# Will this change to a Trainium2 kernel pass its check?

The kernel runs 3 model parts in a row (ast, sdxl, stablelm) on the 8 cores of one Trainium2 chip. It is written with Tile and Bass and kept as a source tree under src/, which a build step joins into one file. The check builds it, runs it in the instruction-level simulator with the race detector on, and compares the outputs with a reference. The source before the change passes.

## The change

~~~diff
--- a/src/ast/attention.py
+++ b/src/ast/attention.py
@@ -3,14 +3,12 @@
 from src.common.mlp import Norm, share
 from src.common.qkv import GROUPS, Split, kqv
 from src.common.residual import project
-def qkv(k, p, i, x, filler, after_share=None):
+def qkv(k, p, i, x, filler, after_own=lambda: None):
     cols = p.cols
     g, b = (lambda c, key=key: p.early.get((key, i), c) for key in ("g_a", "b_a"))
     share(k, p, Norm(EPS, g, b, NORM_BANKS, GROUPS), x, filler, buffer=p.hTq)
-    if after_share:
-        after_share()
     k.warm(1, k.arena.banks[5])
-    kqv(k, p, Split(f"ast{i}", HEADS, CHUNKS, bias=lambda b: cols.by_layer("b_kq", i, b)))
+    kqv(k, p, Split(f"ast{i}", HEADS, CHUNKS, bias=lambda b: cols.by_layer("b_kq", i, b)), after_own)
 def out(k, p, i):
     nc = k.nc
     k.dve.wait(nc.vector, p.x_mark)
--- a/src/ast/layer.py
+++ b/src/ast/layer.py
@@ -25,7 +25,7 @@
         else:
             qkv(k, p, i, x, lambda: (memory.turn(k, sdxl), k.warm(5, k.arena.banks[5])))
         v_bias = lambda u, i=i: p.cols.by_layer("b_v", i, u)[:HEAD]
-        attend(k, p, HEADS, window=(28, 31)[i], v_bias=v_bias)
+        attend(k, p, HEADS, window=31, v_bias=v_bias)
         out(k, p, i)
         if i == 1:
             sdxl.load_wide(k, ("b_o",))
--- a/src/ast/mlp.py
+++ b/src/ast/mlp.py
@@ -51,7 +51,7 @@
     for j in range(2):
         k.stream.release(f"ast{i}_down{j}", m)
     tally, mark = p.got["sum"]
-    k.stream.window(8, (tally, mark))
+    k.stream.window((11, 8)[i], (tally, mark))
     tally.wait(nc.tensor, mark)
     for (_, _, at, cols), bank in zip(PIECES, banks):
         part = slice(at, at + cols)
--- a/src/ast/plan.py
+++ b/src/ast/plan.py
@@ -62,5 +62,5 @@
         first = [Side("x", lambda: k.side("x", self.x_in[:], k.ins["ast_x"][:, :]), 1536)]
         w = weights(k)
         wide = [Side(f"ast_wide{i}{key}", lambda i=i, key=key: self.load_wide(k, i, (key,)), 1536) for i in range(LAYERS) for key in WIDE_KEYS]
-        return first + w[0:3] + wide[0:2] + w[3:7] + memory + w[7:10] + wide[2:4] + w[10:]
+        return first + w[0:3] + wide[0:2] + w[3:9] + memory + w[9:10] + wide[2:4] + w[10:]
 
--- a/src/common/qkv.py
+++ b/src/common/qkv.py
@@ -6,7 +6,7 @@
         self.layer, self.heads, self.chunks, self.bias, units = layer, heads, chunks, bias, heads.units
         self.contents = [("k", u) for u in range(units)] + [("q", u) for u in range(units)]
         self.k_blocks = (units + 1) // 2
-def kqv(k, p, s):
+def kqv(k, p, s, after_own=lambda: None):
     units, ex, banks, pool = s.heads.units, k.exchange, k.arena.banks, k.nc.gpsimd
     kq_banks, v_banks = banks[:units], banks[units : min(8, units + DIE)]
     for slots, got in GROUPS:
@@ -15,6 +15,7 @@
             tally.wait(k.nc.tensor, mark)
         else:
             own(k, p, s, kq_banks, v_banks[0])
+            after_own()
             continue
         last = slots is GROUPS[-1][0]
         marks = [block(k, p, s, b, slots, kq_banks[b]) for b in range(s.k_blocks)]
--- a/src/common/stream.py
+++ b/src/common/stream.py
@@ -2,7 +2,7 @@
 from src.common.dims import P
 from src.common.tally import Tally
 STEP = 3200
-AHEAD = 4
+AHEAD = 5
 class Entry:
     def __init__(self, name, chunks, *sources):
         self.name, self.chunks, self.sources, cols = name, chunks, [], 0
--- a/src/sdxl/cross_attention.py
+++ b/src/sdxl/cross_attention.py
@@ -106,7 +106,6 @@
     nc = k.nc
     k.pool.wait(nc.tensor, k.pool.at)
     queries(k, p)
-    k.stream.ahead = 4
     k.stream.window(52)
     k.exchange.sent("mix").wait(nc.vector, k.exchange.sent("mix").at)
     k.pe.wait(nc.scalar, k.pe.at)
--- a/src/sdxl/mlp.py
+++ b/src/sdxl/mlp.py
@@ -27,6 +27,7 @@
     )
     tally, mark = p.got["past"]
     tally.wait(k.nc.gpsimd, mark)
+    k.stream.ahead = 4
     share(k, p, norm, p.x, lambda: k.warm(10, k.arena.banks[5]))
     after_share()
     xb_mark = biased(k, p, c)
--- a/src/sdxl/self_attention.py
+++ b/src/sdxl/self_attention.py
@@ -26,6 +26,7 @@
     k.dve.tick(nc.vector.tensor_tensor(p.xb[:, :WRAP], y0[:, :], bias[:, :WRAP], op=ALU.add))
     m = k.dve.tick(nc.vector.tensor_tensor(p.xb[:, WRAP:], y0[:, : WIDTH - WRAP], bias[:, WRAP:], op=ALU.add))
     tally, mark = p.got["mix"]
+    k.stream.ahead = 5
     k.stream.window(52, (tally, mark))
     tally.wait(nc.tensor, mark)
     ex.sent("y0").wait(nc.vector, ex.sent("y0").at)
~~~

## Review

The change raises AHEAD in the stream from 4 to 5, adds a setting of stream.ahead to 5 in sdxl/self_attention.py, moves the setting of 4 from sdxl/cross_attention.py to sdxl/mlp.py, moves memory behind two more weights in the ast plan, changes two windows in ast and delays a callback. The question for this read: how does src/common/stream.py place its buffers, and what do window and ahead control?

~~~text
$ cat -n src/common/stream.py | sed -n '1,80p'
1	from src.common.arena import RING
2	from src.common.dims import P
3	from src.common.tally import Tally
4	STEP = 3200
5	AHEAD = 4
6	class Entry:
7	    def __init__(self, name, chunks, *sources):
8	        self.name, self.chunks, self.sources, cols = name, chunks, [], 0
9	        for src in sources:
10	            self.sources.append((cols, src.shape[-1], src))
11	            cols += src.shape[-1]
12	        self.cols = cols
13	        self.bytes = 2 * chunks * cols
14	        self.offset = self.ap = None
15	        self.marks = []
16	        self.freed = None
17	class Side:
18	    def __init__(self, name, emit, size):
19	        self.name, self.emit, self.bytes = name, emit, size
20	class Stream:
21	    def __init__(self, k):
22	        self.k, self.nc, self.eng = k, k.nc, k.nc.sync
23	        self.sems = [Tally(k.tc, f"load{i}") for i in range(2 * AHEAD)]
24	        self.queue, self.resident, self.by_name, self.late = [], [], {}, []
25	        self.head = 0
26	        self.steps = []
27	        self.ahead = 3
28	    def add(self, items):
29	        self.queue += items
30	        for e in items:
31	            assert e.name not in self.by_name, e.name
32	            self.by_name[e.name] = e
33	    def use(self, name, eng=None):
34	        e = self.by_name[name]
35	        while e.ap is None:
36	            self.late.append(self.queue[0].name)
37	            assert self._next(), f"{name}: the ring is too small for this order"
38	        for tally, mark in e.marks:
39	            tally.wait(eng or self.nc.tensor, mark)
40	        return e.ap
41	    def release(self, name, mark=None):
42	        self.by_name[name].freed = self.k.pe.at if mark is None else mark
43	    def window(self, kilobytes, *after):
44	        left = 1024 * kilobytes
45	        while self.queue and self.queue[0].bytes <= left:
46	            size = self.queue[0].bytes
47	            for tally, mark in after:
48	                tally.wait(self.eng, mark)
49	            if not self._next():
50	                return
51	            left -= size
52	    def _next(self):
53	        e = self.queue[0]
54	        if isinstance(e, Side):
55	            self.queue.pop(0)
56	            e.emit()
57	            return True
58	        at = self.head if self.head + e.bytes <= RING else 0
59	        over = [r for r in self.resident if r.offset < at + e.bytes and r.offset + r.bytes > at]
60	        if any(r.freed is None for r in over):
61	            return False
62	        self.queue.pop(0)
63	        for r in over:
64	            self.k.pe.wait(self.eng, r.freed)
65	        self.resident = [r for r in self.resident if r not in over] + [e]
66	        e.offset = at
67	        flat = self.k.arena.ring[:, at // 2 : at // 2 + e.bytes // 2]
68	        e.ap = flat.rearrange("p (c m) -> p c m", c=e.chunks)
69	        step = max(1, STEP // (2 * e.cols))
70	        for c in range(0, e.chunks, step):
71	            part = slice(c, min(c + step, e.chunks))
72	            self._step([(e.ap[:, part, at : at + n], src[:, part]) for at, n, src in e.sources])
73	        e.marks = self.steps[-AHEAD:]
74	        self.head = at + e.bytes
75	        return True
76	    def _step(self, moves):
77	        if len(self.steps) >= self.ahead:
78	            tally, mark = self.steps[-self.ahead]
79	            tally.wait(self.eng, mark)
80	        tally = self.sems[len(self.steps) % len(self.sems)]
~~~

A ring at offset head holds entries; overwrites wait on pe marks in r.freed; each step waits for the step `ahead` places earlier, and readers wait on the last AHEAD steps. The stream's steps take tallies in rotation from self.sems; their count is 2*AHEAD, so it grows from 8 to 10. The question for this search: on which lines of src/ are ahead, AHEAD, window and the RING size used, and in which files?

~~~text
$ grep -rnE '\bahead\b|AHEAD|\.window\(|RING' src
src/sdxl/self_attention.py:29:    k.stream.window(52, (tally, mark))
src/sdxl/mlp.py:34:    k.stream.ahead = 3
src/sdxl/mlp.py:35:    k.stream.window(9, (k.pe, k.pe.at))
src/sdxl/mlp.py:71:    k.stream.window(9, *got.values())
src/sdxl/cross_attention.py:109:    k.stream.ahead = 4
src/sdxl/cross_attention.py:110:    k.stream.window(52)
src/schedule.py:27:        k.stream.window(9)
src/common/arena.py:3:RING = 91 * 1024
src/common/arena.py:4:KEPT = RING
src/common/arena.py:93:        self.ring = self.put("ring", [P, RING // 2], BF16, 0)
src/common/stream.py:1:from src.common.arena import RING
src/common/stream.py:5:AHEAD = 4
src/common/stream.py:23:        self.sems = [Tally(k.tc, f"load{i}") for i in range(2 * AHEAD)]
src/common/stream.py:27:        self.ahead = 3
src/common/stream.py:58:        at = self.head if self.head + e.bytes <= RING else 0
src/common/stream.py:73:        e.marks = self.steps[-AHEAD:]
src/common/stream.py:77:        if len(self.steps) >= self.ahead:
src/common/stream.py:78:            tally, mark = self.steps[-self.ahead]
src/common/mlp.py:60:            k.stream.window(c.windows[got], (tally, mark))
src/common/attend.py:7:    k.stream.window(window, p.got["v"])
src/ast/mlp.py:54:    k.stream.window(8, (tally, mark))
src/ast/attention.py:20:    k.stream.window(13, (tally, mark))
src/stablelm/inputs.py:15:    k.stream.window(40, *p.got["lm_h"])
~~~

The lists show ahead is set at stream.py 27, sdxl/mlp.py 34 and cross_attention.py 109, and RING is 91 KB in arena.py. In ast/layer.py attend gets its window. Question: which argument name do the calls of qkv pass, after_share or after_own, and what does that callback do?

~~~text
$ cat -n src/ast/layer.py | sed -n '1,41p'
1	from src.ast.attention import out, qkv
2	from src.ast.config import HEADS, LAYERS, WIDTH
3	from src.ast.mlp import mlp
4	from src.common.attend import attend
5	from src.common.consts import clear_qk, zero_row
6	from src.common.dims import CORES, HEAD, OWN
7	from src.common.norm import measure
8	from src.sdxl import memory
9	def run(k, p, warm, more_loads, stages, sdxl):
10	    nc = k.nc
11	    loaded = k.loaded("x", nc.vector)
12	    for a in (0, 384):
13	        measure(k, p.x_in[:, a : a + 384], *loaded)
14	    k.warm(8, k.arena.banks[5])
15	    p.early.turn(k.arena.banks[0])
16	    def first_steps():
17	        p.cols.turn(k.arena.banks[6])
18	        clear_qk(k, p.Q, p.K, p.V, slice(0, HEADS.units))
19	        p.x_mark = k.dve.tick(nc.vector.tensor_copy(p.x[:, :WIDTH], p.x_in[:]))
20	    for i in range(LAYERS):
21	        x = p.x_in if i == 0 else p.x
22	        p.ones = zero_row(k, p.Q) if i else 0
23	        if i == 0:
24	            qkv(k, p, i, x, warm, first_steps)
25	        else:
26	            qkv(k, p, i, x, lambda: (memory.turn(k, sdxl), k.warm(5, k.arena.banks[5])))
27	        v_bias = lambda u, i=i: p.cols.by_layer("b_v", i, u)[:HEAD]
28	        attend(k, p, HEADS, window=(28, 31)[i], v_bias=v_bias)
29	        out(k, p, i)
30	        if i == 1:
31	            sdxl.load_wide(k, ("b_o",))
32	        if i == 0:
33	            rest = slice(HEADS.units, 5)
34	            mlp(k, p, i, False, warm, lambda: clear_qk(k, p.Q, p.K, p.V, rest), between={12: more_loads})
35	        else:
36	            between = {4 * (n + 1): stage for n, stage in enumerate(stages)}
37	            mlp(k, p, i, True, lambda: memory.keys_values(k, sdxl), lambda: memory.send(k, sdxl), between)
38	def gather(k, p, y0_all):
39	    k.dve.wait(k.nc.gpsimd, p.x_mark)
40	    k.exchange.send("y0", lambda me, to: [(p.y0[:, :], y0_all[me * OWN : (me + 1) * OWN, :])] if to == 0 else [])
41	    k.exchange.got("y0", CORES)
~~~

In ast/plan.py the change moves the list memory past two weights. Question: which entries are w[7] and w[8], and where does memory stand among the sides?

~~~text
$ cat -n src/ast/plan.py | sed -n '1,65p'
1	from src.ast.config import CHUNKS, HEADS, LAYERS, OWN_BLOCKS, WIDTH
2	from src.common.heads import V_COLS
3	from src.common.arena import KEPT, KEPT_PLAN, SHARED, SHARED_PLAN
4	from src.common.consts import Columns
5	from src.common.dims import BF16, DIE, F32, HEAD, OWN, P, UNIT
6	from src.common.stream import Entry, Side, rows
7	from src.common.tally import Slot
8	EARLY_KEYS = ("g_a", "b_a")
9	COLUMN_KEYS = ("g_m", "b_m", "b_up")
10	WIDE_KEYS = ("b_o", "b_down")
11	OWN_HEADS = HEADS.units * HEAD
12	def early_columns(k):
13	    parts = [(key, k.ins[f"ast_{key}"].rearrange("l n -> (l n)")) for key in EARLY_KEYS]
14	    return Columns(k, "ast_early", KEPT + KEPT_PLAN["cols"][0], parts, SHARED + SHARED_PLAN["scratch"][0])
15	def columns(k):
16	    parts = [(key, k.ins[f"ast_{key}"].rearrange("l n -> (l n)")) for key in COLUMN_KEYS]
17	    b_k, b_q, b_v = (k.ins[f"ast_b_{key}"] for key in "kqv")
18	    parts.append(("b_kq", [(0, 0, b_k[:, 0:P]), (2, 0, b_k[:, P:]), (2, HEAD, b_q[:, :HEAD]), (4, 0, b_q[:, HEAD:])]))
19	    parts.append(("b_v", [(0, 0, b_v[:, 0:P]), (2, 0, b_v[:, HEAD:]), (4, 0, b_v[:, P:]), (4, HEAD, b_v[:, :HEAD])]))
20	    return Columns(k, "ast", KEPT + KEPT_PLAN["cols"][0] + 96, parts, SHARED + SHARED_PLAN["scratch"][0] + 256)
21	def weights(k):
22	    out = []
23	    for i in range(LAYERS):
24	        of = lambda key: k.ins[f"ast_w_{key}"][i]
25	        out.append(Entry(f"ast{i}_kq", CHUNKS, rows(of("k"), 0, CHUNKS), rows(of("q"), 0, CHUNKS)))
26	        out += [Entry(f"ast{i}_{key}", CHUNKS, rows(of(key), 0, CHUNKS)) for key in ("v", "o")]
27	        out += [Entry(f"ast{i}_up{j}", CHUNKS, rows(of("up"), 0, CHUNKS, WIDTH * j, WIDTH)) for j in range(2)]
28	        out += [Entry(f"ast{i}_down{j}", CHUNKS, rows(of("down"), CHUNKS * j, CHUNKS)) for j in range(2)]
29	    return out
30	class Plan:
31	    def __init__(self, k):
32	        a = k.arena
33	        self.x_in = a.put("x_in", [OWN, WIDTH], BF16, SHARED + SHARED_PLAN["PT1"][0])
34	        self.x = a.kept("x", [OWN, WIDTH], F32, tag="ast_x")
35	        self.xb = a.kept("xb", [OWN, WIDTH], F32, tag="ast_xb")
36	        self.y0 = a.put("ast_y0", [OWN, WIDTH], BF16, KEPT + KEPT_PLAN["x"][0] + 3072)
37	        self.wide = a.kept("wide", [OWN, 2 * len(WIDE_KEYS), WIDTH], BF16, tag="ast_wide")
38	        self.hTq = a.shared("ast_hTq", [P, DIE, CHUNKS, OWN], BF16)
39	        self.Q = a.shared("Q", [P, 5 * UNIT], BF16)
40	        self.K = a.shared("K", [P, 2, 5, UNIT], BF16)
41	        self.V = a.shared("V", [P, 2, 5, 3, V_COLS], BF16)
42	        self.mixT = a.shared("mixT", [P, 2 * UNIT], BF16, tag="ast_mixT")
43	        self.mix_in = a.kept("mix_in", [P, 10, OWN], BF16)
44	        self.maxima = (a.kept("nm2", [P, 2, 3, 2], F32), a.kept("nmb", [P, 2, 4], BF16), a.kept("recs", [P, 2, 4], F32))
45	        self.mixn = [Slot(a.shared(f"mixn{i}", [P, 3, HEAD], BF16)[:]) for i in range(2)]
46	        self.PT = [Slot(a.shared(f"PT{i}", [P, 6, UNIT], BF16)[:]) for i in range(2)]
47	        self.hT_all = a.shared("ast_hT", [P, 2, CHUNKS, OWN], BF16)
48	        self.h_pair_read = None
49	        self.hid = a.shared("ast_hid", [P, OWN_BLOCKS, 2 * OWN], BF16)
50	        self.acts = None
51	        self.part = a.shared("ast_part", [OWN, WIDTH], BF16)
52	        self.sums_in = a.shared("ast_sums", [OWN, WIDTH], BF16)
53	        self.got = {}
54	        self.early, self.cols = early_columns(k), columns(k)
55	    def wide_of(self, key, layer, cols=WIDTH):
56	        return self.wide[:, WIDE_KEYS.index(key) * 2 + layer, :cols]
57	    def load_wide(self, k, i, keys=WIDE_KEYS):
58	        for key in keys:
59	            src = k.ins[f"ast_{key}"][i, :]
60	            k.side(f"{key}{i}", self.wide_of(key, i, src.shape[0]), src.partition_broadcast(OWN))
61	    def items(self, k, memory):
62	        first = [Side("x", lambda: k.side("x", self.x_in[:], k.ins["ast_x"][:, :]), 1536)]
63	        w = weights(k)
64	        wide = [Side(f"ast_wide{i}{key}", lambda i=i, key=key: self.load_wide(k, i, (key,)), 1536) for i in range(LAYERS) for key in WIDE_KEYS]
65	        return first + w[0:3] + wide[0:2] + w[3:7] + memory + w[7:10] + wide[2:4] + w[10:]
~~~

ast/layer.py uses sdxl/memory.py for its memory turns. Question: what turns the sdxl memory, and on which marks does it wait?

~~~text
$ cat -n src/sdxl/memory.py | sed -n '1,80p'
1	from src.common.dims import BF16, HEAD, P
2	from src.sdxl.config import MEM, MEM_CHUNKS, OWN_KV
3	def constants(k, p):
4	    nc = k.nc
5	    def pool(emit):
6	        k.pool.wait(nc.gpsimd, k.pool.at)
7	        k.pool.tick(emit())
8	    pool(lambda: nc.gpsimd.memset(p.Vc[:, :, HEAD], 1.0))
9	    pool(lambda: nc.gpsimd.memset(p.nmcT[:], 0.0))
10	    pool(lambda: nc.gpsimd.tensor_copy(p.onehot[:], k.ident[:, 0:4].unsqueeze(2).to_broadcast([P, 4, P])))
11	def clear_q2(k, p):
12	    nc = k.nc
13	    k.pe.wait(nc.gpsimd, k.pe.at)
14	    for side, rows in ((0, slice(HEAD, P)), (1, slice(0, HEAD))):
15	        k.pool.wait(nc.gpsimd, k.pool.at)
16	        k.pool.tick(nc.gpsimd.memset(p.q2[rows, :, side, :], 0.0))
17	def turn(k, p):
18	    nc, banks = k.nc, k.arena.banks
19	    k.loaded("mem", nc.tensor)
20	    for h in range(2):
21	        bank = banks[4 + h]
22	        bank.claim(nc.tensor)
23	        out = bank.ap.bitcast(BF16)
24	        for j in range(8):
25	            c = 8 * h + j
26	            ins = nc.tensor.transpose(out[:, j * P : (j + 1) * P], p.mem[:, c * P : (c + 1) * P], k.ident[:])
27	        k.pe.wait(nc.scalar, k.pe.tick(ins))
28	        dst = p.memT[:, 8 * h : 8 * h + 8, :]
29	        k.act.tick(nc.scalar.copy(dst, out.rearrange("p (c m) -> p c m", c=8)))
30	        bank.give(k.act)
31	    p.memT_mark = k.act.at
32	def keys_values(k, p):
33	    keys(k, p)
34	    values(k, p)
35	def keys(k, p):
36	    nc, bank = k.nc, k.arena.banks[4]
37	    w = k.stream.use("sdxl_ck")
38	    k.act.wait(nc.tensor, p.memT_mark)
39	    bank.claim(nc.tensor)
40	    for rows, col in ((P, 0), (OWN_KV - P, P)):
41	        for c in range(MEM_CHUNKS):
42	            ins = nc.tensor.matmul(
43	                bank.ap[:rows, col : col + MEM], lhsT=w[:, c, col : col + rows], rhs=p.memT[:, c, :], start=c == 0, stop=c == MEM_CHUNKS - 1
44	            )
45	    m = k.pe.tick(ins)
46	    k.stream.release("sdxl_ck", m)
47	    k.pe.wait(nc.scalar, m)
48	    k.act.tick(nc.scalar.copy(p.k_own[:, 0, :], bank.ap[:, :MEM]))
49	    k.act.tick(nc.scalar.copy(p.k_own[: OWN_KV - P, 1, :], bank.ap[: OWN_KV - P, MEM : 2 * MEM]))
50	    bank.give(k.act)
51	def values(k, p):
52	    nc, bank = k.nc, k.arena.banks[5]
53	    w = k.stream.use("sdxl_cv")
54	    bank.claim(nc.tensor)
55	    for c in range(MEM_CHUNKS):
56	        ins = nc.tensor.matmul(bank.ap[:, :OWN_KV], lhsT=p.memT[:, c, :], rhs=w[:, c, :], start=c == 0, stop=c == MEM_CHUNKS - 1)
57	    m = k.pe.tick(ins)
58	    k.stream.release("sdxl_cv", m)
59	    k.pe.wait(nc.scalar, m)
60	    k.act.tick(nc.scalar.copy(p.v_own[:], bank.ap[:, :OWN_KV]))
61	    bank.give(k.act)
62	    p.v_own_mark = k.act.at
63	def send(k, p):
64	    k.act.wait(k.nc.gpsimd, p.v_own_mark)
65	    k.exchange.send("memory", lambda me, to: key_moves(p, me) + value_moves(p, me))
66	    p.got["memory"] = k.exchange.got("memory", 8)
67	def cuts(start, count, *steps):
68	    edges = {0, count}
69	    for origin, step in steps:
70	        edges |= {e for e in range(1, count) if (start + e - origin) % step == 0}
71	    edges = sorted(edges)
72	    return [(a, b - a) for a, b in zip(edges, edges[1:])]
73	def key_moves(p, me):
74	    out, first = [], OWN_KV * me
75	    for s, n in cuts(first, OWN_KV, (0, P), (first, P)):
76	        g = first + s
77	        out.append((p.k_own[s % P : s % P + n, s // P, :], p.KTc[g % P : g % P + n, g // P, :]))
78	    return out
79	def value_moves(p, me):
80	    return [(p.v_own[:], p.Vs[:, OWN_KV * me : OWN_KV * (me + 1)])]
~~~

These lines show first_steps turns p.cols and copies x_in to p.x, and that memory.turn reads k.loaded("mem"). Question: what do own, block and kqv write and read before the point where after_own is now to run?

~~~text
$ cat -n src/common/qkv.py | sed -n '1,80p'
1	from src.common.dims import ACTF, ALU, DIE, HEAD, OWN, P, UNIT
2	from src.common.heads import QUARTER, by_chunk, far_plan
3	GROUPS = (((0,), None), ((1,), "pair_a"), ((2, 3), "die_a"))
4	class Split:
5	    def __init__(self, layer, heads, chunks, bias=None):
6	        self.layer, self.heads, self.chunks, self.bias, units = layer, heads, chunks, bias, heads.units
7	        self.contents = [("k", u) for u in range(units)] + [("q", u) for u in range(units)]
8	        self.k_blocks = (units + 1) // 2
9	def kqv(k, p, s):
10	    units, ex, banks, pool = s.heads.units, k.exchange, k.arena.banks, k.nc.gpsimd
11	    kq_banks, v_banks = banks[:units], banks[units : min(8, units + DIE)]
12	    for slots, got in GROUPS:
13	        if got:
14	            tally, mark = p.got[got]
15	            tally.wait(k.nc.tensor, mark)
16	        else:
17	            own(k, p, s, kq_banks, v_banks[0])
18	            continue
19	        last = slots is GROUPS[-1][0]
20	        marks = [block(k, p, s, b, slots, kq_banks[b]) for b in range(s.k_blocks)]
21	        if last:
22	            for b, mark in enumerate(marks):
23	                evacuate(k, p, s, b, kq_banks[b], mark)
24	            if "past" in p.got:
25	                tally, mark = p.got["past"]
26	                tally.wait(pool, mark)
27	            send(k, p, "k", far_plan(units, K=p.K))
28	        for slot in slots:
29	            values(k, p, s, slot, v_banks[slot % len(v_banks)])
30	        if last:
31	            k.stream.release(f"{s.layer}_v")
32	            send(k, p, "v", far_plan(units, V=p.V))
33	        for b in range(s.k_blocks, units):
34	            mark = block(k, p, s, b, slots, kq_banks[b])
35	            if last:
36	                evacuate(k, p, s, b, kq_banks[b], mark)
37	    k.stream.release(f"{s.layer}_kq")
38	    p.h_pair_read = (k.pe, k.pe.at)
39	def send(k, p, name, plan):
40	    for tally in (k.dve, k.act):
41	        tally.wait(k.nc.gpsimd, tally.at)
42	    k.exchange.send(name, plan, distances=(DIE,))
43	    p.got[name] = k.exchange.got(name, 1)
44	def own(k, p, s, kq_banks, v_bank):
45	    nc, T = k.nc, k.nc.tensor
46	    w, wv = k.stream.use(f"{s.layer}_kq"), k.stream.use(f"{s.layer}_v")
47	    cols, last = s.heads.units * HEAD, len(p.h_ready) - 1
48	    for n, (c, tally, mark) in enumerate(p.h_ready):
49	        tally.wait(T, mark)
50	        h = p.hTq[:, 0:1, c, :].rearrange("p s (c t) -> p s c t", t=QUARTER)
51	        for b, bank in enumerate(kq_banks):
52	            if n == 0:
53	                bank.claim(T)
54	            T.matmul(by_chunk(bank.ap[:, :UNIT], 0, 1), lhsT=w[:, c, b * P : (b + 1) * P], rhs=h, start=n == 0, stop=n == last)
55	        if n == 0:
56	            v_bank.claim(T)
57	        ins = T.matmul(v_bank.ap[:OWN, :cols], lhsT=p.hTq[:, 0, c, :], rhs=wv[:, c, :], start=n == 0, stop=n == last)
58	    v_rows(k, p, s, 0, v_bank, k.pe.tick(ins))
59	def block(k, p, s, b, slots, bank):
60	    w = k.stream.use(f"{s.layer}_kq")
61	    a, z = slots[0], slots[-1] + 1
62	    out = by_chunk(bank.ap[:, :UNIT], a, z - a)
63	    for c in range(s.chunks):
64	        h = p.hTq[:, a:z, c, :].rearrange("p s (c t) -> p s c t", t=QUARTER)
65	        ins = k.nc.tensor.matmul(out, lhsT=w[:, c, b * P : (b + 1) * P], rhs=h, start=c == 0, stop=c == s.chunks - 1)
66	    return k.pe.tick(ins)
67	def evacuate(k, p, s, b, bank, mark):
68	    nc = k.nc
69	    for side, (eng, tally) in enumerate(((nc.vector, k.dve), (nc.scalar, k.act))):
70	        name, u = s.contents[2 * b + side]
71	        rows = slice(side * HEAD, (side + 1) * HEAD)
72	        sent = k.exchange.sent("k")
73	        if name == "k":
74	            sent.wait(eng, sent.at)
75	        k.pe.wait(eng, mark)
76	        dst = p.K[0:HEAD, 0, u, :] if name == "k" else p.Q[0:HEAD, u * UNIT : (u + 1) * UNIT]
77	        src, bias = bank.ap[rows, :UNIT], s.bias(b)[rows] if s.bias else None
78	        if eng is nc.vector:
79	            tally.tick(nc.vector.tensor_copy(dst, src) if bias is None else nc.vector.tensor_scalar(dst, src, bias, None, ALU.add))
80	        else:
~~~

The layer file passes first_steps by position, so it binds to after_own. Question: what does clear_qk clear, on which engine and after which waits, and how do Columns.turn and by_layer work, with which PSUM bank?

~~~text
$ cat -n src/common/consts.py | sed -n '1,66p'
1	from src.common.dims import ALU, BF16, F32, HEAD, P, UNIT
2	def identity(k):
3	    nc, ident = k.nc, k.ident
4	    m = k.pool.tick(nc.gpsimd.memset(ident[:], 1.0))
5	    k.pool.wait(nc.gpsimd, m)
6	    k.pool.tick(
7	        nc.gpsimd.affine_select(
8	            out=ident[:], in_=ident[:], pattern=[[1, P]], compare_op=ALU.is_equal, fill=0.0, base=0, channel_multiplier=-1
9	        )
10	    )
11	    k.ident_mark = k.pool.at
12	class Columns:
13	    def __init__(self, k, name, offset, parts, rows_at):
14	        self.k, self.name, self.parts, self.first = k, f"{name}_cols", parts, {}
15	        total, self.layer_cols = 0, {}
16	        for key, src in parts:
17	            n = max(row + s.shape[0] for row, _, s in src) if isinstance(src, list) else src.shape[-1] // P
18	            self.first[key] = total
19	            self.layer_cols[key] = n // 2
20	            total += n
21	        assert total <= P
22	        self.total = total
23	        self.rows = k.arena.put(f"{name}_rows", [P, P], BF16, rows_at)
24	        self.cols = k.arena.put(f"{name}_cols", [P, total], F32, offset)
25	    def load(self, queue, keys=None):
26	        for key, src in self.parts:
27	            at = self.first[key]
28	            if keys is not None and key not in keys:
29	                continue
30	            if isinstance(src, list):
31	                for row, col, s in src:
32	                    n, m = s.shape
33	                    self.k.side(self.name, self.rows[at + row : at + row + n, col : col + m], s, queue)
34	            else:
35	                n = src.shape[-1] // P
36	                self.k.side(self.name, self.rows[at : at + n, :], src.rearrange("(n p) -> n p", p=P), queue)
37	    def turn(self, bank):
38	        k, nc = self.k, self.k.nc
39	        k.loaded(self.name, nc.tensor)
40	        k.pool.wait(nc.tensor, k.ident_mark)
41	        bank.claim(nc.tensor)
42	        out = bank.ap.bitcast(BF16)[:, : self.total]
43	        m = k.pe.tick(nc.tensor.transpose(out, self.rows[: self.total, :], k.ident[: self.total, : self.total]))
44	        k.pe.wait(nc.vector, m)
45	        m = k.dve.tick(nc.vector.tensor_copy(self.cols[:], out))
46	        bank.give(k.dve)
47	        for eng in (nc.vector, nc.scalar):
48	            k.dve.wait(eng, m)
49	    def by_layer(self, key, layer, n):
50	        at = self.first[key] + 2 * n + layer
51	        return self.cols[:, at : at + 1]
52	    def get(self, key, start=0, n=1):
53	        key, layer = key if key not in self.first else (key, 0)
54	        at = self.first[key] + layer * self.layer_cols[key] + start
55	        return self.cols[:, at : at + n]
56	def clear_qk(k, Q, K, V, units):
57	    nc = k.nc
58	    k.dve.tick(nc.vector.memset(V[:, 0, units, :, HEAD:], 1.0))
59	    k.dve.tick(nc.vector.memset(Q[64:P, units.start * UNIT : units.stop * UNIT], 0.0))
60	    k.dve.wait(nc.vector, k.dve.tick(nc.vector.memset(K[64:P, :, units], 0.0)))
61	    k.dve.tick(nc.vector.memset(K[64:65, :, units], 1.0))
62	def zero_row(k, Q):
63	    nc = k.nc
64	    k.pe.wait(nc.gpsimd, k.pe.at)
65	    k.pool.wait(nc.gpsimd, k.pool.at)
66	    return k.pool.tick(nc.gpsimd.memset(Q[64:65], 0.0))
~~~

The callback's three parts are cols.turn, clear_qk and the copy to p.x. The ast plan shows sides and weights that the windows load. Question: in which order does schedule.py open the windows and add the queue items, before and between the sections?

~~~text
$ cat -n src/schedule.py | sed -n '1,63p'
1	from concourse import mybir
2	from src.ast import layer as ast
3	from src.ast import plan as ast_plan
4	from src.common.chip import rank_of
5	from src.common.consts import identity
6	from src.common.core import Core
7	from src.common.dims import BF16, TOKENS
8	from src.common.norm import NormBuffers
9	from src.common.section import hand_over, section
10	from src.sdxl import layer as sdxl
11	from src.sdxl import memory
12	from src.sdxl import plan as sdxl_plan
13	from src.stablelm import layer as lm
14	from src.stablelm import plan as lm_plan
15	from src.stablelm.config import BLOCKS
16	def run(tc, ins, outs):
17	    nc = tc.nc
18	    k = Core(tc, ins, outs)
19	    k.norm = NormBuffers(k)
20	    y0_all = nc.dram_tensor("y0_all", [TOKENS, 768], BF16)
21	    y1_all = nc.dram_tensor("y1_all", [TOKENS, 1280], BF16)
22	    a = ast_plan.Plan(k)
23	    s = sdxl_plan.Plan(k, a)
24	    q = lm_plan.Plan(k, s)
25	    with section(k, "ast_sdxl", apart=(y0_all,), late=lambda: hand_over(k, y0_all, "y0", ranks=(0,))):
26	        k.stream.add(stream_order(k, a, s, q))
27	        k.stream.window(9)
28	        a.early.load(nc.scalar)
29	        a.cols.load(nc.scalar)
30	        q.load_table(k)
31	        k.start_warm()
32	        identity(k)
33	        k.norm.start(k)
34	        memory.constants(k, s)
35	        def warm():
36	            k.warm(10, k.arena.banks[5])
37	        def more_loads():
38	            s.cols.load(nc.sync)
39	            q.cols.load(nc.sync)
40	            q.load_angles(k, nc.sync)
41	        stages = [lambda: s.cols.turn(k.arena.banks[6]), *lm_plan.constants(k, q, *k.arena.banks[6:8])]
42	        ast.run(k, a, warm, more_loads, stages, s)
43	        sdxl.attention(k, s, a.y0, a.x_mark, lambda: ast.gather(k, a, y0_all))
44	    store(tc, outs[0], y0_all)
45	    with section(k, "sdxl_lm", apart=(y1_all,), late=lambda: hand_over(k, y1_all, "y1", ranks=(0,), eng=nc.sync)):
46	        sdxl.rest(k, s, a.y0, lambda: lm.clear(k, q))
47	        lm.norm(k, q)
48	        sdxl.gather(k, s, y1_all)
49	    store(tc, outs[1], y1_all)
50	    with section(k, "lm", apart=q.rows):
51	        lm.rest(k, q)
52	        for t in range(3):
53	            hand_over(k, q.rows[t], f"lm_y{t}", ranks=(0,))
54	        k.exchange.drain()
55	    for (first, n), rows in zip(BLOCKS, q.rows):
56	        store(tc, outs[2][first : first + n, :], rows)
57	    print("loads outside the windows:", k.stream.late)
58	def stream_order(k, a, s, q):
59	    return a.items(k, s.memory_items(k)) + sdxl_plan.weights(k) + lm_plan.weights(k)
60	def store(tc, out, src):
61	    for arm in tc.SwitchCoreId([mybir.EngineType.SP]):
62	        if rank_of(arm) == 0:
63	            tc.nc.sync.dma_start(out=out[:, :], in_=src[: out.shape[0], :])
~~~

Order and sizes decide placement. Question: what are the sdxl memory items with their sizes, and the sdxl weights that follow them in the queue?

~~~text
$ cat -n src/sdxl/plan.py | sed -n '1,69p'
1	from src.common.arena import KEPT, KEPT_PLAN, SHARED, SHARED_PLAN
2	from src.common.consts import Columns
3	from src.common.dims import BF16, DIE, F32, HEAD, OWN, P, UNIT
4	from src.common.stream import Entry, Side, rows
5	from src.common.tally import Slot
6	from src.sdxl.config import CHUNKS, MEM, MEM_CHUNKS, OWN_BLOCKS, OWN_KV, WIDTH
7	COLUMN_KEYS = ("g_a", "b_a", "g_c", "b_c", "g_m", "b_m", "b_gate", "b_up")
8	WIDE_KEYS = ("b_o", "b_co", "b_down")
9	def halves(k, key):
10	    w = k.ins[f"sdxl_w_{key}"]
11	    return [Entry(f"sdxl_{key}{i}", CHUNKS, rows(w, 0, CHUNKS, 640 * i, 640)) for i in range(2)]
12	def memory_weights(k):
13	    return [Entry(f"sdxl_{key}", MEM_CHUNKS, rows(k.ins[f"sdxl_w_{key}"], 0, MEM_CHUNKS)) for key in ("ck", "cv")]
14	def weights(k):
15	    k_q_v = [rows(k.ins[f"sdxl_w_{key}"], 0, CHUNKS) for key in "kqv"]
16	    out = [Entry("sdxl_kq", CHUNKS, *k_q_v[:2]), Entry("sdxl_v", CHUNKS, k_q_v[2])]
17	    for key in ("o", "cq", "co"):
18	        out += halves(k, key)
19	    for i in range(2):
20	        for key in ("gate", "up"):
21	            out.append(Entry(f"sdxl_{key}{i}", CHUNKS, rows(k.ins[f"sdxl_w_{key}"], 0, CHUNKS, 640 * i, 640)))
22	    out += [Entry(f"sdxl_down{i}", 5, rows(k.ins["sdxl_w_down"], 5 * i, 5)) for i in range(2)]
23	    return out
24	class Plan:
25	    def __init__(self, k, ast):
26	        a = k.arena
27	        self.got = ast.got
28	        self.cols = self.columns(k)
29	        self.x = a.kept("x", [OWN, WIDTH], F32, tag="sdxl_x")
30	        self.xb = a.kept("xb", [OWN, WIDTH], F32, tag="sdxl_xb")
31	        self.y1 = a.kept("x", [OWN, WIDTH], BF16, tag="sdxl_y1")
32	        self.wide = a.kept("wide", [OWN, len(WIDE_KEYS), WIDTH], BF16, tag="sdxl_wide")
33	        self.hTq, self.h_pair_read = a.shared("sdxl_hTq", [P, DIE, CHUNKS, OWN], BF16), None
34	        self.Q, self.K, self.V, self.PT, self.mixn, self.mix_in = ast.Q, ast.K, ast.V, ast.PT, ast.mixn, ast.mix_in
35	        self.maxima = ast.maxima
36	        self.mixT = a.shared("mixT", [P, 3 * UNIT], BF16, tag="sdxl_mixT")
37	        self.mem = a.shared("mem", [MEM, MEM_CHUNKS * P], BF16)
38	        self.memT = a.shared("memT", [P, MEM_CHUNKS, MEM], BF16)
39	        self.k_own = a.kept("kvc", [P, 2, MEM], BF16, tag="k_own")
40	        self.v_own = a.put("v_own", [MEM, OWN_KV], BF16, KEPT + KEPT_PLAN["kvc"][0] + 512)
41	        self.KTc = a.shared("KTc", [P, CHUNKS, MEM], BF16)
42	        self.Vs = a.shared("Vs", [MEM, WIDTH], BF16)
43	        self.Vc = a.shared("Vc", [MEM, 2 * CHUNKS, HEAD + 2], BF16)
44	        self.onehot = a.kept("onehot", [P, 4, P], BF16)
45	        self.q2 = a.shared("q2", [P, CHUNKS, 2, OWN], BF16)
46	        self.nmc = a.kept("nmc", [OWN, 2 * CHUNKS], BF16)
47	        self.nmcT = a.kept("nmcT", [P, 3, 2 * OWN], BF16)
48	        self.PTc = a.shared("PTc", [P, 2 * CHUNKS, OWN], BF16)
49	        self.mix_tok = a.shared("mix_tok", [OWN, 2 * CHUNKS, HEAD], BF16)
50	        self.rec = a.kept("stats", [OWN, 2 * CHUNKS], F32, tag="sdxl_rec")
51	        self.hT_all = a.shared("hT_all", [P, 4, CHUNKS, OWN], BF16)
52	        self.acts = [Slot(a.shared(f"act{i}", [P, UNIT], BF16)[:]) for i in range(2)]
53	        self.hid = a.shared("hid", [P, OWN_BLOCKS, 4 * OWN], BF16)
54	        self.part = a.shared("sdxl_part", [P, 3, WIDTH], BF16)
55	        self.sums_in = a.shared("sums_in", [OWN, 4, WIDTH], BF16)
56	    def wide_of(self, key):
57	        return self.wide[:, WIDE_KEYS.index(key), :]
58	    def columns(self, k):
59	        parts = [(key, k.ins[f"sdxl_{key}"][:]) for key in COLUMN_KEYS]
60	        return Columns(k, "sdxl", KEPT + KEPT_PLAN["cols"][0] + 480, parts, SHARED + SHARED_PLAN["scratch"][0] + 512)
61	    def memory_items(self, k):
62	        return [
63	            Side("mem", lambda: k.side("mem", self.mem[:], k.ins["sdxl_mem"][:, :]), 4096),
64	            *memory_weights(k),
65	        ]
66	    def load_wide(self, k, keys):
67	        k.dve.wait(k.nc.sync, k.dve.at)
68	        for key in keys:
69	            k.side(f"sdxl_{key}", self.wide_of(key), k.ins[f"sdxl_{key}"][:].partition_broadcast(OWN))
~~~

Question: how does src/ast/mlp.py set its windows, entries, release marks and the changed window?

~~~text
$ cat -n src/ast/mlp.py | sed -n '1,60p'
1	from src.ast.config import CHUNKS, EPS, NORM_BANKS, OWN_BLOCKS, PIECES
2	from src.common.dims import OWN
3	from src.common.mlp import Mlp, Norm, biased, hidden, share
4	from src.common.residual import add
5	SDXL_WRAP = 512
6	def mlp(k, p, i, last, filler, after_share=None, between={}):
7	    cols = p.cols
8	    norm = Norm(EPS, lambda c: cols.get(("g_m", i), c), lambda c: cols.get(("b_m", i), c), NORM_BANKS, (((0,), None), ((1,), "pair")))
9	    c = Mlp(
10	        f"ast{i}",
11	        CHUNKS,
12	        OWN_BLOCKS,
13	        gated=False,
14	        bias=lambda name, m: cols.get(("b_up", i), m),
15	        wide=(f"b_down{i}", p.wide_of("b_down", i)),
16	        norm=norm,
17	        entry=lambda name, m: (f"ast{i}_up{m // CHUNKS}", m % CHUNKS, m % CHUNKS == CHUNKS - 1),
18	        windows=dict(pair=24),
19	    )
20	    share(k, p, norm, p.x, filler)
21	    if after_share:
22	        after_share()
23	    xb_mark = biased(k, p, c)
24	    hidden(k, p, c, between)
25	    sibling(k, p, i)
26	    own(k, p, i, xb_mark, p.y0 if last else p.x, cuts=(SDXL_WRAP,) if last else ())
27	def product(k, p, i, group, bank, at, cols, stop):
28	    for m in range(OWN_BLOCKS):
29	        w = k.stream.use(f"ast{i}_down{m // CHUNKS}")
30	        lhsT = p.hid[:, m, group * OWN : (group + 1) * OWN]
31	        ins = k.nc.tensor.matmul(bank.ap[:OWN, :cols], lhsT=lhsT, rhs=w[:, m % CHUNKS, at : at + cols], start=m == 0, stop=stop and m == OWN_BLOCKS - 1)
32	    return ins
33	def sibling(k, p, i):
34	    nc, ex = k.nc, k.exchange
35	    ex.sent("sum").wait(nc.vector, ex.sent("sum").at)
36	    for (_, _, at, cols), bank in zip(PIECES, k.arena.banks[0:2]):
37	        bank.claim(nc.tensor)
38	        k.pe.wait(nc.vector, k.pe.tick(product(k, p, i, 1, bank, at, cols, True)))
39	        k.dve.tick(nc.vector.tensor_copy(p.part[:, at : at + cols], bank.ap[:OWN, :cols]))
40	        bank.give(k.dve)
41	    k.dve.wait(nc.gpsimd, k.dve.at)
42	    ex.send("sum", lambda me, to: [(p.part[:], p.sums_in[:])], distances=(1,))
43	    p.got["sum"] = ex.got("sum", 1)
44	def own(k, p, i, xb_mark, x, cuts):
45	    nc = k.nc
46	    banks = k.arena.banks[2:4]
47	    for (_, _, at, cols), bank in zip(PIECES, banks):
48	        bank.claim(nc.tensor)
49	        ins = product(k, p, i, 0, bank, at, cols, False)
50	    m = k.pe.tick(ins)
51	    for j in range(2):
52	        k.stream.release(f"ast{i}_down{j}", m)
53	    tally, mark = p.got["sum"]
54	    k.stream.window(8, (tally, mark))
55	    tally.wait(nc.tensor, mark)
56	    for (_, _, at, cols), bank in zip(PIECES, banks):
57	        part = slice(at, at + cols)
58	        ins = nc.tensor.matmul(bank.ap[:OWN, :cols], lhsT=k.ident[:OWN, :OWN], rhs=p.sums_in[:, part], start=False, stop=True)
59	        k.pe.wait(nc.vector, k.pe.tick(ins))
60	        p.x_mark = add(k, x, p.xb, bank, at, cols, xb_mark, cuts)
~~~

The windows in attend use p.got["v"]. Question: which waits does src/common/attend.py take on DVE, Act and the exchange before PE reads Q, K and V and before PT1 (where x_in lies) is written?

~~~text
$ cat -n src/common/attend.py | sed -n '1,75p'
1	from src.common.dims import ACTF, ALU, AXIS, BF16, DIE, HEAD, P, SCALE, UNIT
2	from src.common.heads import by_chunk, mix_plan
3	from src.common.tally import Slot
4	def attend(k, p, heads, window, before=None, gelu=True, v_bias=None):
5	    ex, nc = k.exchange, k.nc
6	    att = Attention(k, heads, p)
7	    k.stream.window(window, p.got["v"])
8	    def after_unit(u):
9	        ex.drain("k", "v")
10	        for tally in (k.act, k.dve):
11	            tally.wait(nc.gpsimd, tally.at)
12	        ex.send("mix", mix_plan(heads, u, p.mixT, p.mix_in), distances=range(DIE))
13	        if u == heads.units - 1:
14	            n = ex.sent("past").at // 8
15	            ex.send("past", lambda me, to: [(k.ident[:32, 0:1], k.token[:, n : n + 1])], distances=(DIE,))
16	            p.got["past"] = ex.got("past", 1)
17	    ready = [(k.pool, p.ones), (k.act, k.act.at), (k.dve, k.dve.at)]
18	    for eng in (nc.scalar, nc.vector):
19	        ex.sent("mix").wait(eng, ex.sent("mix").at)
20	    if before:
21	        before()
22	    k.warm(2, k.arena.banks[7])
23	    att.run(ready, p.got["k"], p.got["v"], after_unit, v_bias)
24	    p.got["mix"] = ex.got("mix", DIE * heads.units)
25	    if gelu:
26	        nc.scalar.preload_act_table(ACTF.Gelu_apprx_tanh)
27	    k.warm(8, k.arena.banks[5])
28	class Attention:
29	    def __init__(self, k, heads, p):
30	        self.k, self.h = k, heads
31	        self.Q, self.K, self.V, self.mixT, self.PT, self.mixn = p.Q, p.K, p.V, p.mixT, p.PT, p.mixn
32	        b = k.arena.banks
33	        self.s_banks, self.t_banks, self.a_bank, self.r_bank = b[0:2], [b[2:4], b[4:6]], b[6], b[7]
34	        self.turn_bank = Slot(self.r_bank.ap[:HEAD])
35	        self.turn_bank.credits = list(self.r_bank.credits)
36	        self.nm2, self.nmb, self.recs = p.maxima
37	        self.row_marks, self.t_marks, self.norm_marks, self.scored = {}, {}, {}, 0
38	    def run(self, ready, far_k, far_v, after_unit, v_bias):
39	        nc = self.k.nc
40	        self.far_k, self.far_v, self.after_unit, self.v_bias = far_k, far_v, after_unit, v_bias
41	        for tally, mark in ready:
42	            tally.wait(nc.tensor, mark)
43	        last = self.last = self.h.units - 1
44	        steps = [(0, tb, half) for half in range(2) for tb in range(3)]
45	        steps += [(u, tb, half) for u in range(1, last + 1) for tb in range(3) for half in range(2)]
46	        def scores(n, warm=0):
47	            for s in steps[:n]:
48	                self.score(*s)
49	                self.k.warm(warm, self.a_bank, 2 * P)
50	            del steps[:n]
51	        scores(7, warm=1)
52	        self.row(0)
53	        scores(1)
54	        lag = None
55	        for u in range(last):
56	            for j in range(3):
57	                self.probs(u, j)
58	                scores(1)
59	                if j == 2 and u + 1 < last:
60	                    self.row(u + 1)
61	                if u + 1 == last and j > 0:
62	                    self.row(last, j - 1)
63	                if lag is not None:
64	                    self.values(*lag)
65	                lag = (u, j)
66	                if j == 2 and u > 0:
67	                    self.turn(u - 1)
68	                scores(1)
69	        self.row(last, 2)
70	        self.block_probs(0)
71	        self.values(*lag)
72	        self.block_probs(1)
73	        self.block_values(0)
74	        self.turn(last - 1)
75	        self.block_probs(2)
~~~

own calls v_rows, whose body lies past line 80 of qkv.py. Question: on which engine does v_rows write V, and what does values claim?

~~~text
$ cat -n src/common/qkv.py | sed -n '78,103p'
78	        if eng is nc.vector:
79	            tally.tick(nc.vector.tensor_copy(dst, src) if bias is None else nc.vector.tensor_scalar(dst, src, bias, None, ALU.add))
80	        else:
81	            tally.tick(nc.scalar.copy(dst, src) if bias is None else nc.scalar.activation(dst, src, ACTF.Identity, bias=bias))
82	        bank.give(tally)
83	def values(k, p, s, slot, bank):
84	    nc, cols = k.nc, s.heads.units * HEAD
85	    w = k.stream.use(f"{s.layer}_v")
86	    bank.claim(nc.tensor)
87	    for c in range(s.chunks):
88	        ins = nc.tensor.matmul(bank.ap[:OWN, :cols], lhsT=p.hTq[:, slot, c, :], rhs=w[:, c, :], start=c == 0, stop=c == s.chunks - 1)
89	    v_rows(k, p, s, slot, bank, k.pe.tick(ins))
90	def v_rows(k, p, s, slot, bank, mark):
91	    nc, units = k.nc, s.heads.units
92	    cols = units * HEAD
93	    to, engines = slice(QUARTER * slot, QUARTER * (slot + 1)), ((nc.vector, k.dve), (nc.scalar, k.act))
94	    for chunk in range(3):
95	        eng, tally = engines[(slot + chunk) % 2]
96	        sent = k.exchange.sent("v")
97	        sent.wait(eng, sent.at)
98	        k.pe.wait(eng, mark)
99	        rows = slice(QUARTER * chunk, QUARTER * (chunk + 1))
100	        dst, src = p.V[to, 0, 0:units, chunk, 0:HEAD], bank.ap[rows, :cols].rearrange("p (u e) -> p u e", u=units)
101	        tally.tick(nc.vector.tensor_copy(dst, src) if eng is nc.vector else nc.scalar.copy(dst, src))
102	    for _, tally in engines:
103	        bank.give(tally)
~~~

own ends in v_rows, which writes V columns 0:HEAD on DVE and Act. Hazards: the delayed clear; PT1 against x_in; ring wrap; kq1 and mem before use. Sums use 9216 for ast_o, with three units per core likely from the Plan shapes. Question: does the changed kernel run clean?

## Verdict

1. The change lets five stream steps run, reorders ast loads and delays first_steps until after own.
2. Stream: step n waits for n-ahead (stream.py 77-79); readers wait for the last AHEAD steps (73). AHEAD is now five and ahead is at most five (it starts at 3), so older steps are covered. While ahead stays the same, step n+10, on the same tally, is issued after n ended.
3. Late callback: own touches hTq, PSUM and V columns 0:HEAD (qkv.py 100); clear_qk writes V from HEAD and Q, K from row 64 (consts.py 58-61). evacuate, which reads the bias, comes after cols.turn and its waits. Bank 6 is claimed by turn and again by values. send waits for dve.at (qkv.py 40), and attend makes PE wait for it (attend.py 17, 41), before PT1 over x_in is likely written.
4. Loads, likely sizes: attend 0 takes o, wide and both ups; out takes down0; the pair window takes down1 9216, kq 4608, v 2304, mem 4096 of 24576; the sum window takes ck and cv, 10240 of 11264. So mem precedes memory.turn.
5. Ring: kq1, v1, ck, cv still fill 52992 to 70144, so later offsets stay; tenants are released before the wrap, and stream.py 60-64 guards it.
6. Weightiest risk: a count of sum met early. The o1 load follows that wait on sync, and layer 1 needs o1.

Forecast: passes.

## The check

~~~text
tile_stack_ast_sdxl_stablelm.py: 38 modules, 2257 lines
Relative error of output 0 in the simulator: 3.939e-03
Relative error of output 1 in the simulator: 4.773e-03
Relative error of output 2 in the simulator: 4.949e-03
1 passed
~~~

## What the pass rests on

The changed kernel passed with low errors. The choice that decides most is likely the reader's wait on the last AHEAD steps at stream.py line 73. Question: which lines of src/ use a stream entry?

~~~text
$ grep -rnE 'stream\.(use|ahead|window)|steps\[|AHEAD' src
src/sdxl/self_attention.py:29:    k.stream.ahead = 5
src/sdxl/self_attention.py:30:    k.stream.window(52, (tally, mark))
src/sdxl/mlp.py:30:    k.stream.ahead = 4
src/sdxl/mlp.py:35:    k.stream.ahead = 3
src/sdxl/mlp.py:36:    k.stream.window(9, (k.pe, k.pe.at))
src/sdxl/mlp.py:47:                w = k.stream.use(f"sdxl_down{m // 5}")
src/sdxl/mlp.py:72:    k.stream.window(9, *got.values())
src/sdxl/memory.py:37:    w = k.stream.use("sdxl_ck")
src/sdxl/memory.py:53:    w = k.stream.use("sdxl_cv")
src/sdxl/cross_attention.py:14:        w = k.stream.use(f"sdxl_cq{half}")
src/sdxl/cross_attention.py:109:    k.stream.window(52)
src/schedule.py:27:        k.stream.window(9)
src/common/stream.py:5:AHEAD = 5
src/common/stream.py:23:        self.sems = [Tally(k.tc, f"load{i}") for i in range(2 * AHEAD)]
src/common/stream.py:73:        e.marks = self.steps[-AHEAD:]
src/common/stream.py:78:            tally, mark = self.steps[-self.ahead]
src/common/mlp.py:47:            w = k.stream.use(entry)
src/common/mlp.py:60:            k.stream.window(c.windows[got], (tally, mark))
src/common/mlp.py:70:                w = k.stream.use(entry)
src/common/attend.py:7:    k.stream.window(window, p.got["v"])
src/common/attend.py:47:            for s in steps[:n]:
src/common/attend.py:50:            del steps[:n]
src/common/qkv.py:47:    w, wv = k.stream.use(f"{s.layer}_kq"), k.stream.use(f"{s.layer}_v")
src/common/qkv.py:61:    w = k.stream.use(f"{s.layer}_kq")
src/common/qkv.py:86:    w = k.stream.use(f"{s.layer}_v")
src/common/residual.py:7:        w = k.stream.use(f"{layer}{entry}")
src/ast/mlp.py:29:        w = k.stream.use(f"ast{i}_down{m // CHUNKS}")
src/ast/mlp.py:54:    k.stream.window((11, 8)[i], (tally, mark))
src/ast/attention.py:18:    k.stream.window(13, (tally, mark))
src/stablelm/output.py:15:    w = k.stream.use("lm_o")
src/stablelm/inputs.py:15:    k.stream.window(40, *p.got["lm_h"])
src/stablelm/weights.py:9:        w = k.stream.use(f"lm_{name}")
src/stablelm/weights.py:25:        w = k.stream.use(f"lm_{name}", nc.vector)
src/stablelm/heads.py:9:    w = k.stream.use(f"lm_{name}")
~~~

Steps are DMAs of one queue, nc.sync. The question for this search: does a page in docs say whether DMAs started on one queue finish in order?

~~~text
$ grep -rnE '(same|one) queue|out of order|complete in order|finish in order|in any order' docs
(library or docs, not printed)
~~~

The window of 52 opens both in self_attention and in cross_attention, at lines printed earlier. Question: how do the queries in src/sdxl/cross_attention.py use cq entries, and is each entry's chunk 0 read directly after its own use?

~~~text
$ cat -n src/sdxl/cross_attention.py | sed -n '1,60p'
1	from src.common.dims import ACTF, ALU, AXIS, BF16, HEAD, OWN, P, SCALE
2	from src.common.norm import layer_norm
3	from src.common.residual import project
4	from src.sdxl.config import CHUNKS, EPS, MEM, NORM_BANKS, PIECES
5	GROUPS = ((0, 4), (4, 4), (8, 2))
6	V_COLS = HEAD + 1
7	def queries(k, p):
8	    nc, cols = k.nc, p.cols
9	    g, b = (lambda c: cols.get("g_c", c)), (lambda c: cols.get("b_c", c))
10	    filler = lambda: k.warm(10, k.arena.banks[5])
11	    ready = layer_norm(k, p.x, EPS, NORM_BANKS, g, b, filler=filler)
12	    k.warm(1, k.arena.banks[5])
13	    for half, bank in enumerate(k.arena.banks[0:2]):
14	        w = k.stream.use(f"sdxl_cq{half}")
15	        bank.claim(nc.tensor)
16	        for n, (c, tally, mark) in enumerate(ready):
17	            tally.wait(nc.tensor, mark)
18	            for j in range(5):
19	                out, lhsT = bank.ap[:, j * OWN : (j + 1) * OWN], w[:, c, j * P : (j + 1) * P]
20	                ins = nc.tensor.matmul(out, lhsT=lhsT, rhs=k.norm.hT[:, c, :], start=(n, j) == (0, 0), stop=n == CHUNKS - 1, skip_group_check=True)
21	        m = k.pe.tick(ins)
22	        k.stream.release(f"sdxl_cq{half}", m)
23	        k.pe.wait(nc.vector, m)
24	        src = bank.ap[:, : 5 * OWN].rearrange("p (j n) -> p j n", j=5)
25	        for side, rows in enumerate((slice(0, HEAD), slice(HEAD, P))):
26	            k.dve.tick(nc.vector.tensor_copy(p.q2[rows, 5 * half : 5 * half + 5, side, :], src[rows]))
27	        bank.give(k.dve)
28	    k.norm.hT_free = [(k.pe, k.pe.at)]
29	    k.dve.wait(nc.tensor, k.dve.at)
30	def scores(k, p, n):
31	    nc = k.nc
32	    bank = k.arena.banks[n % 2]
33	    bank.claim(nc.tensor)
34	    for j in range(4):
35	        pair, side = 2 * n + j // 2, j % 2
36	        ins = nc.tensor.matmul(bank.ap[:OWN, j * MEM : (j + 1) * MEM], lhsT=p.q2[:, pair, side, :], rhs=p.KTc[:, pair, :], start=True, stop=True)
37	    k.pe.wait(nc.vector, k.pe.tick(ins))
38	    src = bank.ap[:OWN].rearrange("t (j m) -> t j m", j=4)
39	    k.dve.tick(nc.vector.tensor_reduce(p.nmc[:, 4 * n : 4 * n + 4], src, axis=AXIS.X, op=ALU.max, negate=True))
40	    bank.give(k.dve)
41	    return k.dve.at
42	def maxima(k, p, g, mark):
43	    nc, bank = k.nc, k.arena.banks[7]
44	    first, count = GROUPS[g]
45	    k.dve.wait(nc.tensor, mark)
46	    bank.claim(nc.tensor)
47	    out = bank.ap.bitcast(BF16)[:count, : 2 * OWN]
48	    for side in range(2):
49	        src = p.nmc[:, 2 * first + side : 2 * (first + count) : 2]
50	        ins = nc.tensor.transpose(out[:, side * OWN : (side + 1) * OWN], src, k.ident[:OWN, :OWN])
51	    k.pe.wait(nc.scalar, k.pe.tick(ins))
52	    k.act.tick(nc.scalar.copy(p.nmcT[:count, g, :], out))
53	    bank.give(k.act)
54	    return k.act.at
55	def probs(k, p, g, mark):
56	    nc = k.nc
57	    first, count = GROUPS[g]
58	    k.act.wait(nc.tensor, mark)
59	    marks = []
60	    for half in range(count // 2):
~~~

The page 05-dma-engines.md, lines 425 and 427, says of one queue on one SDMA engine that the completion of a later descriptor promises only that earlier ones are done reading, not that their writes are done, and that data is known to be in place when its completion semaphore has received the whole increment. queries uses cq0 and reads it at once. Question: does the check report an unordered access when readers wait for one step fewer than may be outstanding?

Line 73 of stream.py gives each entry the marks of the last AHEAD steps of the whole stream. With ahead 5, sync has waited for steps up to n-5 when it issues step n, so five steps may still be writing. With four marks, the first step of a five-step sdxl entry loaded at ahead 5 is covered by neither sync nor its reader on PE. PE should then read the first chunks of a ring entry, such as cq or co, with nothing ordering the load before it: a data race, reported as RaceCondition.

~~~diff
--- a/src/common/stream.py
+++ b/src/common/stream.py
@@ -70,7 +70,7 @@
         for c in range(0, e.chunks, step):
             part = slice(c, min(c + step, e.chunks))
             self._step([(e.ap[:, part, at : at + n], src[:, part]) for at, n, src in e.sources])
-        e.marks = self.steps[-AHEAD:]
+        e.marks = self.steps[-(AHEAD - 1):]
         self.head = at + e.bytes
         return True
     def _step(self, moves):
~~~

Data race: RaceCondition on the ring, between a weight DMA on nc.sync and a matmul on PE that reads an sdxl entry loaded at ahead 5. The build itself should go through.

~~~text
tile_stack_ast_sdxl_stablelm.py: 38 modules, 2257 lines
Relative error of output 0 in the simulator: 3.939e-03
Relative error of output 1 in the simulator: 4.773e-03
Relative error of output 2 in the simulator: 4.949e-03
1 passed
~~~

The result showed a pass with four marks per entry, so these runs did not need the fifth mark; why is not shown. The next candidate is the order of mem in the queue. Question: what are HEADS, CHUNKS and WIDTH in src/ast/config.py?

~~~text
$ cat -n src/ast/config.py | sed -n '1,9p'
1	from src.common.heads import Heads
2	LAYERS = 2
3	WIDTH = 768
4	CHUNKS = 6
5	OWN_BLOCKS = 12
6	PIECES = (("", 0, 0, 384), ("", 384, 384, 384))
7	NORM_BANKS = ((0, 2, False), (2, 3, True), (3, 5, False), (5, 6, True))
8	EPS = 1e-5
9	HEADS = Heads(3)
~~~

mem is queued as a Side, and k.loaded reads its tally from k.loads by name. The question for this search: on which lines of src/ does mem get loaded or waited for, and does anything else create that key?

~~~text
$ grep -rnE '"mem"|\.loads|memory_items|memory\.turn' src
src/sdxl/plan.py:37:        self.mem = a.shared("mem", [MEM, MEM_CHUNKS * P], BF16)
src/sdxl/plan.py:61:    def memory_items(self, k):
src/sdxl/plan.py:63:            Side("mem", lambda: k.side("mem", self.mem[:], k.ins["sdxl_mem"][:, :]), 4096),
src/sdxl/memory.py:19:    k.loaded("mem", nc.tensor)
src/schedule.py:59:    return a.items(k, s.memory_items(k)) + sdxl_plan.weights(k) + lm_plan.weights(k)
src/common/core.py:13:        self.loads = {}
src/common/core.py:32:        if name not in self.loads:
src/common/core.py:33:            self.loads[name] = Tally(self.tc, f"load_{name}")
src/common/core.py:34:        self.loads[name].tick((queue or self.nc.sync).dma_start(out=out, in_=in_), 16)
src/common/core.py:36:        tally = self.loads[name]
src/ast/layer.py:26:            qkv(k, p, i, x, lambda: (memory.turn(k, sdxl), k.warm(5, k.arena.banks[5])))
src/stablelm/plan.py:60:        k.loads["lm_table"] = Tally(k.tc, "load_lm_table")
src/stablelm/plan.py:61:        k.loads["lm_table"].tick(k.nc.gpsimd.dma_start(out=self.tables[:], in_=table[:]), 16)
~~~

The tally of mem in loads is created by name at core.py lines 32-33 and read at line 36; that of lm_table is created at stablelm/plan.py line 60. The delayed cols.turn now stands after own and before evacuate. Question: does the check report a race when Act no longer waits for the copy into p.cols?

Columns.turn copies the turned columns on DVE and then makes Act wait for that copy (consts.py 45-48). With cols.turn behind own, evacuate on Act reads the b_kq bias soon after it (qkv.py 82), having waited for PE's block mark, and PE claims banks[6], with the copy's credit, for slot 3 after that evacuate. Without the Act wait no other printed line seems to order DVE's write of ast_cols before Act's read in layer 0, so the race detector should report a data race.

~~~diff
--- a/src/common/consts.py
+++ b/src/common/consts.py
@@ -44,7 +44,7 @@
         k.pe.wait(nc.vector, m)
         m = k.dve.tick(nc.vector.tensor_copy(self.cols[:], out))
         bank.give(k.dve)
-        for eng in (nc.vector, nc.scalar):
+        for eng in (nc.vector,):
             k.dve.wait(eng, m)
     def by_layer(self, key, layer, n):
         at = self.first[key] + 2 * n + layer
~~~

Data race: RaceCondition on ast_cols, between the DVE tensor_copy in Columns.turn, line 45 of consts.py, and the Act activation in evacuate, line 82 of qkv.py, in layer 0.

~~~text
tile_stack_ast_sdxl_stablelm.py: 38 modules, 2257 lines
E   concourse.bass_interp.WorkerRaceCondition: Worker process crashed during simulation: 1 (exit code 1), 2 (exit code 1), 3 (exit code 1), 4 (exit code 1), 5 (exit code 1), 6 (exit code 1), 7 (exit code 1), 8 (exit code 1)
E   Worker 1 raised bass_rust.RaceCondition: Single-core race (core 0)
E   READ(timed_kernel/ast_cols_127) without proper synchronization with prior op WRITE(timed_kernel/ast_cols_127) which is DVE instruction #15, but this READ is only synchronized with DVE instructions through #12.
E   Prior Instruction I-670 : DVE TensorCopy wait:S[pe_done]>=7 out=[dt.float32@timed_kernel/ast_cols_127_set:[[60, 128], [1, 60]]] in=[dt.bfloat16@psum_set+6144:[[8192, 128], [1, 60]]]  update:S[dve_done]++1 layer=timed_kernel
E   Current Instruction I-724 : ACT Activation wait:S[pe_done]>=12 out=[dt.bfloat16@timed_kernel/K_109_set+384:[[3840, 64], [1, 384]]] in=[dt.float32@psum_set+262144:[[4096, 64], [1, 384]], dt.float32@timed_kernel/ast_cols_127_set+3888:[[60, 64], [1, 1]], 1, 0] func=ActivationFunctionType.Identity  update:S[act_done]++1 layer=timed_kernel
E   Prior WRITE AP: PhysicalAccessPattern(ap=[[60, 128], [1, 60]], offset=0, dtype=dt.float32, dynamic_ap_info=None, memref='timed_kernel/ast_cols_127', memsetref='timed_kernel/ast_cols_127_set', shape_register=None, bass_ap=None)
E   Current READ AP: PhysicalAccessPattern(ap=[[60, 64], [1, 1]], offset=3888, dtype=dt.float32, dynamic_ap_info=None, memref='timed_kernel/ast_cols_127', memsetref='timed_kernel/ast_cols_127_set', shape_register=None, bass_ap=None)
E   Shadow view of prior WRITE:122
E   Shadow view of current READ:165
E   Prior Instruction Traceback:
E     File "test_sim_stack_ast_sdxl_stablelm.py", line 1161, in test_tile_stack_ast_sdxl_stablelm
E       _rtest()
E     File "test_sim_stack_ast_sdxl_stablelm.py", line 867, in test_tile_stack_ast_sdxl_stablelm
E       _ret = tile_stack_ast_sdxl_stablelm_kernel(tc, ins, outs)
E     File "src/main.py:35, in tile_stack_ast_sdxl_stablelm_kernel
E       schedule__run(tc, ins, outs)
E     File "src/schedule.py:42, in schedule__run
E       ast_layer__run(k, a, warm, more_loads, stages, s)
E     File "src/ast/layer.py:24, in ast_layer__run
E       ast_attention__qkv(k, p, i, x, warm, first_steps)
E     File "src/ast/attention.py:11, in ast_attention__qkv
E       common_qkv__kqv(k, p, common_qkv__Split(f"ast{i}", ast_config__HEADS, ast_config__CHUNKS, bias=lambda b: cols.by_layer("b_kq", i, b)), after_own)
E     File "src/common/qkv.py:18, in common_qkv__kqv
E       after_own()
E     File "src/ast/layer.py:17, in first_steps
E       p.cols.turn(k.arena.banks[6])
E     File "src/common/consts.py:45, in turn
E       m = k.dve.tick(nc.vector.tensor_copy(self.cols[:], out))
E   Current Instruction Traceback:
E     File "test_sim_stack_ast_sdxl_stablelm.py", line 1161, in test_tile_stack_ast_sdxl_stablelm
E       _rtest()
E     File "test_sim_stack_ast_sdxl_stablelm.py", line 867, in test_tile_stack_ast_sdxl_stablelm
E       _ret = tile_stack_ast_sdxl_stablelm_kernel(tc, ins, outs)
E     File "src/main.py:35, in tile_stack_ast_sdxl_stablelm_kernel
E       schedule__run(tc, ins, outs)
E     File "src/schedule.py:42, in schedule__run
E       ast_layer__run(k, a, warm, more_loads, stages, s)
E     File "src/ast/layer.py:24, in ast_layer__run
E       ast_attention__qkv(k, p, i, x, warm, first_steps)
E     File "src/ast/attention.py:11, in ast_attention__qkv
...
E     File "src/common/qkv.py:82, in common_qkv__evacuate
E       tally.tick(nc.scalar.copy(dst, src) if bias is None else nc.scalar.activation(dst, src, common_dims__ACTF.Identity, bias=bias))
E   caused by RuntimeError: in instruction I-724: OpDebugInfo(OpDebugInfoData { op_name: None, tensorizer_id: None, filename: Some("tile_stack_ast_sdxl_stablelm.py"), lineno: Some(811), bass_funcname: Some("common_qkv__evacuate"), kernel_name: Some("test_tile_stack_ast_sdxl_stablelm:timed_kernel"), 
E   (The other workers' errors are in this exception's `raised`, and on stderr.)
1 failed
~~~

## Why

In layer 0 the delayed first_steps runs after own in src/common/qkv.py, yet still before evacuate. Columns.turn in src/common/consts.py makes Act wait on dve_done for DVE's copy into ast_cols. The changed kernel passed with that wait; without it the check raised RaceCondition: the copy is DVE instruction #15, and Act's bias read in evacuate was synchronized only through #12. The runs do not isolate what makes the five-step stream or the new load order safe.

The first break slipped in taking a five-step entry's first load as unordered before PE's read under four marks: the check passed and reported no race; why is not shown.

The kernel held where Act waited for DVE's copy into ast_cols before reading its bias, and failed where Act's synchronization with DVE stopped short of that copy.

Read before the verdict: src/common/stream.py:1-80, src/ast/layer.py:1-41, src/ast/plan.py:1-65, src/sdxl/memory.py:1-80, src/common/qkv.py:1-80, src/common/consts.py:1-66, src/schedule.py:1-63, src/sdxl/plan.py:1-69, src/ast/mlp.py:1-60, src/common/attend.py:1-75, src/common/qkv.py:78-103.
